# Will this change to a Trainium2 kernel pass its check?

The kernel runs 3 model parts in a row (gptneo, yuan, nllbd) on the 8 cores of one Trainium2 chip. It is written with Tile and Bass and kept as a source tree under src/, which a build step joins into one file. The check builds it, runs it in the instruction-level simulator with the race detector on, and compares the outputs with a reference. The source before the change passes.

## The change

~~~diff
--- a/src/common/layout.py
+++ b/src/common/layout.py
@@ -10,7 +10,7 @@
     "x1": (106 * K, 2 * K, "load", "norm"),
     "xn": (108 * K, 4 * K, "norm", "norm"),
     "h": (112 * K, 4 * K, "norm", "up"),
-    "hid": (116 * K, 2 * K, "up", "down"),
+    **{f"hid{m}": (116 * K + 256 * m, 256, "up", "down") for m in range(8)},
     "part": (118 * K, 4 * K, "down", "sum0"),
     **{f"w_{n}": (128 * K + 8 * K * i, 8 * K, "load", "qkv") for i, n in enumerate("qkv")},
     "y0_t": (112 * K, 4 * K, "qkv", "qkv"),
@@ -60,7 +60,7 @@
     "wf3_0": (170 * K, 2 * K, "part", "selfproj"),
     "wf3_1": (172 * K, 2 * K, "part", "selfproj"),
     "wf3_2": (174 * K, 2 * K, "part", "selfproj"),
-    "wf3_3": (158 * K, 2 * K, "ln2", "cross"),
+    "wf3_3": (158 * K, 2 * K, "crossfold", "cross"),
     "wf3_up": (40 * K, 8 * K, "crossout", "mlp"),
     "x_blk": (203 * K, 512, "load", "sum0"),
     "y0_blk": (203 * K + 512, 512, "sum0", "qkv"),
@@ -145,7 +145,7 @@
     "s3_1": (1, 1, "selfmix", "selfmix"),
     "p3_t": (2, 1, "selfmix", "selfmix"),
     "mix3": (3, 1, "selfmix", "selfmix"),
-    "fold_cq": (3, 1, "ln2", "ln2"),
+    "fold_cq": (3, 1, "crossfold", "crossfold"),
     "mem_t0": (0, 1, "memory", "memory"),
     "mem_t1": (1, 1, "memory", "memory"),
     "mem_t2": (2, 1, "memory", "memory"),
--- a/src/common/pipe.py
+++ b/src/common/pipe.py
@@ -1,25 +1,36 @@
 ENGINES = ("dve", "act")
+class Step:
+    def __init__(self, bank, fill, turn, empty, ready, out):
+        self.bank, self.fill, self.turn, self.empty, self.ready, self.out = bank, fill, turn, empty, ready, out
 class Pipe:
     def __init__(self, env, name, sets=2):
         self.env, self.name, self.runs = env, name, 0
         alloc = env.tc.alloc_semaphore
         self.sets = [{e: alloc(f"{name}_{e}{i}") for e in ("pe", *ENGINES)} for i in range(sets)]
-    def run(self, steps, reads, outs, empty_reads=()):
+    def run(self, steps, reads, empty_reads=()):
         nc, sem = self.env.nc, self.sets[self.runs % len(self.sets)]
         self.runs += 1
+        with self.env.tc.tile_critical(name=f"{self.name}{self.runs}", done=self._done(sem, steps, reads, empty_reads)):
+            for step in steps:
+                step.fill().then_inc(sem["pe"], 1)
+            seen = {0: -1, 1: -1}
+            for step in steps:
+                if step.ready > seen[step.turn]:
+                    (nc.scalar if step.turn else nc.vector).wait_ge(sem["pe"], step.ready + 1)
+                    seen[step.turn] = step.ready
+                step.empty().then_inc(sem[ENGINES[step.turn]], 1)
+    @staticmethod
+    def _done(sem, steps, reads, empty_reads):
         done = {(sem["pe"], len(steps)): [t[:] for t in reads]}
-        for turn, e in enumerate(ENGINES):
-            mine = [bank for bank, _, t, _, _ in steps if t == turn]
-            if mine:
-                tiles = {id(t): t for t in (*mine, *outs, *empty_reads)}
-                done[(sem[e], len(mine))] = [t[:] for t in tiles.values()]
-        with self.env.tc.tile_critical(name=f"{self.name}{self.runs}", done=done):
-            for _, fill, _, _, _ in steps:
-                fill().then_inc(sem["pe"], 1)
-            seen = {0: -1, 1: -1}
-            for _, _, turn, empty, ready in steps:
-                if ready > seen[turn]:
-                    (nc.scalar if turn else nc.vector).wait_ge(sem["pe"], ready + 1)
-                    seen[turn] = ready
-                empty().then_inc(sem[ENGINES[turn]], 1)
+        last, count = {}, {0: 0, 1: 0}
+        for step in steps:
+            count[step.turn] += 1
+            for tile in (step.bank, step.out):
+                last[id(tile), step.turn] = tile, count[step.turn]
+        for turn, n in count.items():
+            for tile in empty_reads if n else ():
+                last[id(tile), turn] = tile, n
+        for (_, turn), (tile, n) in last.items():
+            done.setdefault((sem[ENGINES[turn]], n), []).append(tile[:])
+        return done
 
--- a/src/gptneo/down.py
+++ b/src/gptneo/down.py
@@ -1,6 +1,6 @@
 from functools import partial
 from src.common.env import P
-from src.common.pipe import Pipe
+from src.common.pipe import Pipe, Step
 from src.common.turn import copy
 from src.gptneo.config import D, MT
 def run(env, hid):
@@ -9,7 +9,7 @@
     part = env.sbuf("part", [P, D])
     def matmul(n, m):
         w = env.w_down[m // 2][:, m % 2, n * 512 : (n + 1) * 512]
-        return nc.tensor.matmul(banks[n][:], hid[:, m, :], w, start=m == 0, stop=m == MT - 1)
+        return nc.tensor.matmul(banks[n][:], hid[m][:], w, start=m == 0, stop=m == MT - 1)
     def fill(n):
         for m in range(MT - 1 if n == 0 else 0):
             for each in range(4):
@@ -17,7 +17,7 @@
         return matmul(n, MT - 1)
     def empty(n):
         return copy(env, n, part[:, n * 512 : (n + 1) * 512], banks[n][:])
-    steps = [(banks[n], partial(fill, n), n % 2, partial(empty, n), n) for n in range(4)]
-    Pipe(env, "down", 1).run(steps, [*env.w_down, hid], [part])
+    steps = [Step(banks[n], partial(fill, n), n % 2, partial(empty, n), n, part) for n in range(4)]
+    Pipe(env, "down", 1).run(steps, [*env.w_down, *hid])
     return part
 
--- a/src/gptneo/up.py
+++ b/src/gptneo/up.py
@@ -1,11 +1,11 @@
 from functools import partial
 from src.common.env import ACT, P
-from src.common.pipe import Pipe
+from src.common.pipe import Pipe, Step
 from src.gptneo.config import KT, MT
 def run(env, k, h):
     nc = env.nc
     banks = [env.psum(f"up{b}", [P, MT // 2, P]) for b in range(2)]
-    hid = env.sbuf("hid", [P, MT, P])
+    hid = [env.sbuf(f"hid{m}", [P, P]) for m in range(MT)]
     bias = k.vecs1["gptneo_b_up"]
     def matmul(m, j):
         return nc.tensor.matmul(
@@ -19,10 +19,9 @@
         return matmul(m, KT - 1)
     def empty(m):
         return nc.scalar.activation(
-            out=hid[:, m, :], in_=banks[m // 4][:, m % 4, :], func=ACT.Gelu_apprx_tanh, bias=bias[:, m : m + 1]
+            out=hid[m][:], in_=banks[m // 4][:, m % 4, :], func=ACT.Gelu_apprx_tanh, bias=bias[:, m : m + 1]
         )
-    order = [(m, 4 * (m // 4) + 3) for m in range(MT)]
-    steps = [(banks[m // 4], partial(fill, m), 1, partial(empty, m), ready) for m, ready in order]
-    Pipe(env, "up", 1).run(steps, [*env.w_up, h], [hid], [k.vecs1.tile])
+    steps = [Step(banks[m // 4], partial(fill, m), 1, partial(empty, m), m // 4 * 4 + 3, hid[m]) for m in range(MT)]
+    Pipe(env, "up", 1).run(steps, [*env.w_up, h], [k.vecs1.tile])
     return hid
 
--- a/src/nllbd/cross.py
+++ b/src/nllbd/cross.py
@@ -2,14 +2,14 @@
 from src.nllbd import attend
 from src.nllbd import fold as folding
 from src.nllbd.config import KT
-def run(env, k, xch, res, mem):
-    w = folding.weights(env, "wf3_3", env.w_att[3], k.gains3["nllbd_g_c"])
+def fold(env, k):
+    env.w_cq3 = folding.weights(env, "wf3_3", env.w_att[3], k.gains3["nllbd_g_c"])
     k.bias_cq = k.stat[:, 47:48]
     row = k.gains3.raw[:, 3 * KT : 4 * KT]
-    add_bias = folding.biases(env, "fold_cq", [(env.w_att[3], 0)], row, k.vecs3["nllbd_b_cq"], k.bias_cq)
+    folding.biases(env, "fold_cq", [(env.w_att[3], 0)], row, k.vecs3["nllbd_b_cq"], k.bias_cq)()
+def run(env, k, xch, res, mem):
     h = attend.normed(env, k, [bank[:] for bank, _ in res], ("c_t0", "c_t1"))
-    add_bias()
-    q = attend.project_t(env, "cq", w, h)
+    q = attend.project_t(env, "cq", env.w_cq3, h)
     q_t = attend.queries(env, k, q, k.bias_cq)
     s = attend.scores(env, k, ("cs_0", "cs_1"), q_t, mem.k_t)
     warm(env, k, "warm_csoft", 4)
--- a/src/nllbd/weights.py
+++ b/src/nllbd/weights.py
@@ -30,10 +30,10 @@
 def second(env, arrived):
     env.stream.hold(arrived)
     env.w_o3.append(_rows_half(env, "w_o", "w_o3", 1))
+    _attention(env, "w_cq")
     outproj.load(env, 1)
 def third(env, arrived):
     env.stream.hold(arrived)
-    _attention(env, "w_cq")
     env.w_co3 = [_rows_half(env, "w_co", "w_co3", half) for half in range(2)]
     env.w_up3 = env.sbuf("w_up3", [P, KT, HID])
     env.stream.load(env.w_up3, _rows(env, "w_up"))
--- a/src/schedule.py
+++ b/src/schedule.py
@@ -33,13 +33,13 @@
             cache.turn(c)
         for c in range(6):
             vals.load(c)
-        warm(env, k, "warm_qkv", 20)
+        warm(env, k, "warm_qkv", 13)
         q = qkv.project(env, k, y0)
         qkv.scale(env, k, q)
         cache.turn(5)
         qkv.turn(env, k, q)
+        qkv.operand(env, k, q)
         cache.turn(6)
-        qkv.operand(env, k, q)
         nllbd_weights.memory(env)
         outproj.load(env, 0)
         for c in (6, 7):
@@ -75,6 +75,7 @@
         nllbd_weights.third(env, heads)
         env.stream.store(env.outs[1][:, 0:1024].rearrange("p (r f) -> p r f", f=128), y1)
         part1 = outproj.partial_sums(env, mix, 1)
+        cross.fold(env, k)
         warm(env, k, "warm_mix", 5)
         selfattn.finish(env, k, res, heads)
         sent1 = outproj.send(xch, part1, 1)
--- a/src/yuan/keys.py
+++ b/src/yuan/keys.py
@@ -1,6 +1,6 @@
 from functools import partial
 from src.common.env import BF16, P
-from src.common.pipe import Pipe
+from src.common.pipe import Pipe, Step
 from src.common.stream import SHORT
 from src.common.turn import copy
 from src.yuan.config import CHUNK, CHUNKS, E, G, SUB, U
@@ -24,8 +24,8 @@
         for i in range(CHUNK):
             n = c * CHUNK + i
             bank = self.env.psum(f"k_t{n % 4}", [P, G, U, SUB], BF16)
-            steps.append((bank, partial(self._fill, bank, c, i), ENGINES[n % 8], partial(self._empty, bank, k_t, n), i))
-        self.pipe.run(steps, [self.raw[c], self.k.ident], [k_t])
+            steps.append(Step(bank, partial(self._fill, bank, c, i), ENGINES[n % 8], partial(self._empty, bank, k_t, n), i, k_t))
+        self.pipe.run(steps, [self.raw[c], self.k.ident])
     def _fill(self, bank, c, i):
         for u in range(U):
             last = self.env.nc.tensor.transpose(bank[:, :, u, :], self.raw[c][:, i, u, :], self.k.ident[:])
--- a/src/yuan/outproj.py
+++ b/src/yuan/outproj.py
@@ -3,7 +3,7 @@
 from src.common.combine import sum_blocks
 from src.common.env import BF16, F32, P
 from src.common.norm import row_stats
-from src.common.pipe import Pipe
+from src.common.pipe import Pipe, Step
 from src.common.turn import copy
 from src.yuan.config import HEADS
 def load(env, half):
@@ -24,8 +24,8 @@
         return last
     def empty(n):
         return copy(env, n, part[:, n * 512 : (n + 1) * 512], banks[n][:])
-    steps = [(banks[n], partial(fill, n), n, partial(empty, n), n) for n in range(2)]
-    Pipe(env, f"yo{half}", 1).run(steps, [mix, w], [part])
+    steps = [Step(banks[n], partial(fill, n), n, partial(empty, n), n, part) for n in range(2)]
+    Pipe(env, f"yo{half}", 1).run(steps, [mix, w])
     return part
 def own_columns(env, y0):
     nc = env.nc
~~~

## Review

The diff moves the first stage of wf3_3 and fold_cq to a stage named crossfold and splits hid into eight slots in src/common/layout.py. Starting from that hunk: which tiles share the bytes 158 K to 160 K and 116 K to 118 K, and during which stages?

~~~text
$ cat -n src/common/layout.py | sed -n '1,80p'
1	K = 1024
2	STAGES = (
3	    "load", "norm", "up", "down", "keys0", "sum0", "keys1", "qkv", "rope", "keys2", "keys3", "probs", "values", "part", "memory", "sum1",
4	    "ln1", "self", "selfproj", "selfmix", "crossfold", "ln2", "cross", "crossmix", "crossout", "ln3", "mlp", "mlpout", "final",
5	)
6	BUFFERS = {
7	    **{f"g_up{i}": (8 * K * i, 8 * K, "load", "up") for i in range(4)},
8	    **{f"g_down{i}": (32 * K + 8 * K * i, 8 * K, "load", "down") for i in range(4)},
9	    "x0": (104 * K, 2 * K, "load", "norm"),
10	    "x1": (106 * K, 2 * K, "load", "norm"),
11	    "xn": (108 * K, 4 * K, "norm", "norm"),
12	    "h": (112 * K, 4 * K, "norm", "up"),
13	    "hid": (116 * K, 2 * K, "up", "down"),
14	    "part": (118 * K, 4 * K, "down", "sum0"),
15	    **{f"w_{n}": (128 * K + 8 * K * i, 8 * K, "load", "qkv") for i, n in enumerate("qkv")},
16	    "y0_t": (112 * K, 4 * K, "qkv", "qkv"),
17	    "sq_junk": (116 * K, 4 * K, "qkv", "qkv"),
18	    "qk_s": (136 * K, 2 * K, "rope", "keys3"),
19	    "qk_cos": (138 * K, 2 * K, "rope", "keys3"),
20	    "qk_sin": (140 * K, 2 * K, "rope", "keys3"),
21	    "qk_rot": (142 * K, 2 * K, "rope", "keys3"),
22	    **{f"k_raw{i}": (152 * K + 8 * K * i, 8 * K, "load", "keys0") for i in range(3)},
23	    **{f"k_raw{i}": (56 * K - 8 * K * (i - 3), 8 * K, "keys0", "keys1") for i in (3, 4)},
24	    **{f"k_raw{i}": (152 * K + 8 * K * (i - 5), 8 * K, "sum0", "keys3" if i == 7 else "keys2") for i in (5, 6, 7)},
25	    **{f"k_t{i}": (64 * K + 8 * K * i, 8 * K, "keys0" if i < 5 else "keys1" if i < 6 else "keys2", "keys3") for i in range(8)},
26	    "s_t": (112 * K, 1 * K, "probs", "probs"),
27	    "p": (113 * K, 1 * K, "probs", "probs"),
28	    "spread": (148 * K, 4 * K, "rope", "probs"),
29	    "p_blk": (118 * K, 4 * K, "probs", "values"),
30	    "zeros": (205 * K + 544, 1 * K, "load", "final"),
31	    **{f"v_raw{i}": (8 * K * i, 8 * K, "qkv", "values") for i in range(8)},
32	    **{f"w_o_{i}": (128 * K + 4 * K * i, 4 * K, "keys2", "crossout") for i in range(2)},
33	    "mix_t": (125 * K + 512, 512, "values", "crossout"),
34	    "yo_part0": (32 * K, 2 * K, "part", "sum1"),
35	    "yo_part1": (34 * K, 2 * K, "crossfold", "final"),
36	    **{f"w_o3_{i}": (64 * K + 8 * K * i, 8 * K, "values", "selfmix") for i in range(2)},
37	    **{f"w_co3_{i}": (80 * K + 8 * K * i, 8 * K, "part", "crossmix") for i in range(2)},
38	    "w_up3": (96 * K, 8 * K, "part", "mlp"),
39	    "w_down3": (104 * K, 8 * K, "part", "mlp"),
40	    **{f"w_att3_{i}": (136 * K + 2 * K * i, 2 * K, "values", "cross") for i in range(4)},
41	    **{f"w_att3_{i}": (160 * K + 2 * K * (i - 4), 2 * K, "keys3", "ln1") for i in (4, 5)},
42	    "mem": (152 * K, 6 * K, "keys3", "memory"),
43	    "mem_t": (118 * K, 6 * K, "memory", "ln1"),
44	    "kc_t": (124 * K, 768, "self", "cross"),
45	    "vc": (124 * K + 768, 768, "self", "crossmix"),
46	    "rows3": (164 * K, 6 * K, "probs", "final"),
47	    "xn3": (0, 2 * K, "self", "mlp"),
48	    "h3": (2 * K, 2 * K, "self", "mlp"),
49	    "q3_t": (4 * K, 256, "self", "cross"),
50	    "k3_t": (4 * K + 256, 256, "self", "self"),
51	    "v3": (4 * K + 512, 256, "self", "selfmix"),
52	    "mix3": (4 * K + 768, 256, "selfmix", "crossmix"),
53	    "p3": (5 * K, 3 * K, "self", "crossmix"),
54	    "pn3": (8 * K, 1536, "self", "crossmix"),
55	    "pt3": (10 * K, 1536, "selfmix", "crossmix"),
56	    "hid3": (12 * K, 1 * K, "mlp", "mlp"),
57	    "part3": (13 * K, 2 * K, "mlp", "final"),
58	    "blk3": (15 * K, 256, "final", "final"),
59	    "res_b": (16 * K, 2 * K, "mlp", "mlp"),
60	    "wf3_0": (170 * K, 2 * K, "part", "selfproj"),
61	    "wf3_1": (172 * K, 2 * K, "part", "selfproj"),
62	    "wf3_2": (174 * K, 2 * K, "part", "selfproj"),
63	    "wf3_3": (158 * K, 2 * K, "ln2", "cross"),
64	    "wf3_up": (40 * K, 8 * K, "crossout", "mlp"),
65	    "x_blk": (203 * K, 512, "load", "sum0"),
66	    "y0_blk": (203 * K + 512, 512, "sum0", "qkv"),
67	    "y0_own": (203 * K, 512, "qkv", "final"),
68	    "y1_blk0": (204 * K, 288, "sum1", "sum1"),
69	    "y1_blk1": (204 * K + 288, 256, "sum1", "final"),
70	    "v_new": (206 * K + 544, 1 * K, "qkv", "probs"),
71	    "q_bf": (144 * K, 512, "rope", "keys3"),
72	    "q_t": (204 * K + 544, 512, "qkv", "keys3"),
73	    "pv_new": (122 * K, 512, "probs", "values"),
74	    "dot_junk": (144 * K + 512, 512, "rope", "keys3"),
75	    "stat": (205 * K + 32, 256, "load", "final"),
76	    "rx_gptneo_parts": (176 * K, 4 * K, "load", "final"),
77	    "rx_gptneo_y": (180 * K, 4 * K, "load", "final"),
78	    "rx_yuan_parts0": (184 * K, 2 * K, "load", "final"),
79	    "rx_yuan_y0": (186 * K, 2 * K + 192, "load", "final"),
80	    "rx_yuan_parts1": (188 * K + 256, 2 * K, "load", "final"),
~~~

Bytes 158 K to 160 K belong to k_raw0 (to keys0) and k_raw5 (to keys2), and wf3_3 now starts at crossfold; 116 K to 118 K goes from hid to sq_junk at qkv. The diff changes the signature of Pipe.run, the type of hid and the w_att order: where in src/ are these used?

~~~text
$ grep -rnE 'Pipe\b|pipe\.run|\bhid\b|"hid|w_att\b|hid3|wf3_|fold_cq|bias_cq|gains3|_attention\(|w_att3|crossfold|\bstage\b' src
src/gptneo/down.py:3:from src.common.pipe import Pipe
src/gptneo/down.py:6:def run(env, hid):
src/gptneo/down.py:12:        return nc.tensor.matmul(banks[n][:], hid[:, m, :], w, start=m == 0, stop=m == MT - 1)
src/gptneo/down.py:21:    Pipe(env, "down", 1).run(steps, [*env.w_down, hid], [part])
src/gptneo/up.py:3:from src.common.pipe import Pipe
src/gptneo/up.py:8:    hid = env.sbuf("hid", [P, MT, P])
src/gptneo/up.py:22:            out=hid[:, m, :], in_=banks[m // 4][:, m % 4, :], func=ACT.Gelu_apprx_tanh, bias=bias[:, m : m + 1]
src/gptneo/up.py:26:    Pipe(env, "up", 1).run(steps, [*env.w_up, h], [hid], [k.vecs1.tile])
src/gptneo/up.py:27:    return hid
src/nllbd/selfattn.py:6:    gain = k.gains3["nllbd_g_a"]
src/nllbd/selfattn.py:7:    env.w_qkv3 = [fold.weights(env, f"wf3_{i}", env.w_att[i], gain) for i in range(3)]
src/nllbd/selfattn.py:9:    row = k.gains3.raw[:, KT : 2 * KT]
src/nllbd/selfattn.py:11:    fold.biases(env, "fold_qkv", [(w, 0) for w in env.w_att[0:3]], row, k.vecs3.tile[:, 0:3], k.bias_qkv)()
src/nllbd/cross.py:6:    w = folding.weights(env, "wf3_3", env.w_att[3], k.gains3["nllbd_g_c"])
src/nllbd/cross.py:7:    k.bias_cq = k.stat[:, 47:48]
src/nllbd/cross.py:8:    row = k.gains3.raw[:, 3 * KT : 4 * KT]
src/nllbd/cross.py:9:    add_bias = folding.biases(env, "fold_cq", [(env.w_att[3], 0)], row, k.vecs3["nllbd_b_cq"], k.bias_cq)
src/nllbd/cross.py:13:    q_t = attend.queries(env, k, q, k.bias_cq)
src/nllbd/mlp.py:7:    env.w_upf3 = env.sbuf("wf3_up", [P, KT, HID])
src/nllbd/mlp.py:9:        folding.rows(env, env.w_upf3, env.w_up3, k.gains3["nllbd_g_m"], j)
src/nllbd/mlp.py:11:    row = k.gains3.raw[:, 5 * KT : 6 * KT]
src/nllbd/mlp.py:20:    banks = [env.psum(f"hid3_{b}", [P, 2, P]) for b in range(2)]
src/nllbd/mlp.py:21:    hid = env.sbuf("hid3", [P, MT, P])
src/nllbd/mlp.py:34:            out=hid[:, m, :], in0=banks[m // 2][:, m % 2, :], scalar1=bias[:, m : m + 1], scalar2=0.0, op0=ALU.add,
src/nllbd/mlp.py:40:                out[c][:], hid[:, m, :], env.w_down3[:, m, c * 512 : (c + 1) * 512], start=False, stop=m == MT - 1
src/nllbd/memory.py:20:        nc.tensor.matmul(mem.kc[:], env.w_att[4][:, j, :], mem.turned[:, j, :], start=j == 0, stop=j == KT - 1)
src/nllbd/memory.py:24:                mem.vc[:, r, :], mem.turned[:, j, r * P : (r + 1) * P], env.w_att[5][:, j, :],
src/nllbd/weights.py:7:def _attention(env, *names):
src/nllbd/weights.py:10:        env.stream.load(env.w_att[i], _rows(env, name))
src/nllbd/weights.py:18:    k.gains3 = Gains(env, "gains3", [("nllbd_" + n, KT) for n in GAINS], queue)
src/nllbd/weights.py:23:    env.w_att = [env.sbuf(f"w_att3_{i}", [P, KT, P]) for i in range(len(ATT))]
src/nllbd/weights.py:26:    _attention(env, "w_ck", "w_cv")
src/nllbd/weights.py:28:    _attention(env, "w_q", "w_k", "w_v")
src/nllbd/weights.py:36:    _attention(env, "w_cq")
src/schedule.py:22:        hid = up.run(env, k, h)
src/schedule.py:23:        part = down.run(env, hid)
src/schedule.py:63:        k.gains3.finish()
src/common/pipe.py:2:class Pipe:
src/common/layout.py:4:    "ln1", "self", "selfproj", "selfmix", "crossfold", "ln2", "cross", "crossmix", "crossout", "ln3", "mlp", "mlpout", "final",
src/common/layout.py:13:    "hid": (116 * K, 2 * K, "up", "down"),
(62 lines in all)
~~~

The grep gave the users: the gptneo hid in up.py and down.py, handed over in schedule.py lines 22 and 23, w_att filled by index in weights.py, wf3_3 and fold_cq in cross.py. From the schedule.py hunks: where do selfattn.finish and cross.run stand?

~~~text
$ cat -n src/schedule.py | sed -n '12,91p'
12	        prologue.loads(env)
13	        for c in range(3):
14	            cache.load(c)
15	        qkv.loads(env)
16	        consts.own_columns(env, k)
17	        consts.build(env, k)
18	        prepare(env, k)
19	        h = prologue.norm(env, k)
20	        k.vecs1.finish(k)
21	        consts.trig(env, k)
22	        hid = up.run(env, k, h)
23	        part = down.run(env, hid)
24	        for c in (3, 4):
25	            cache.load(c)
26	        parts = combine.send(env, xch, part)
27	        for c in range(3):
28	            cache.turn(c)
29	        for c in (5, 6, 7):
30	            cache.load(c)
31	        y0 = combine.total(env, k, xch, parts)
32	        for c in (3, 4):
33	            cache.turn(c)
34	        for c in range(6):
35	            vals.load(c)
36	        warm(env, k, "warm_qkv", 20)
37	        q = qkv.project(env, k, y0)
38	        qkv.scale(env, k, q)
39	        cache.turn(5)
40	        qkv.turn(env, k, q)
41	        cache.turn(6)
42	        qkv.operand(env, k, q)
43	        nllbd_weights.memory(env)
44	        outproj.load(env, 0)
45	        for c in (6, 7):
46	            vals.load(c)
47	        outproj.own_columns(env, y0)
48	        probs.prepare(env, k)
49	        sc = scores.Scores(env, q, cache)
50	        for c in range(6):
51	            sc.chunk(c)
52	        cache.turn(7)
53	        qkv.new_token(env, k, q)
54	        for c in (6, 7):
55	            sc.chunk(c)
56	        nllbd_weights.first(env)
57	        env.stream.store(env.outs[0][:, :], y0[:].rearrange("p r f -> p (r f)"))
58	        p = probs.run(env, k, q, sc.s_t)
59	        nllbd_weights.small(env, k)
60	        mix = vals.run(p)
61	        part0 = outproj.partial_sums(env, mix, 0)
62	        sent0 = outproj.send(xch, part0, 0)
63	        k.gains3.finish()
64	        selfattn.fold_weights(env, k)
65	        k.vecs3.finish(k)
66	        mem = memory.turn(env, k)
67	        y1, stats = outproj.total(env, k, xch, sent0, 0)
68	        selfattn.fold_biases(env, k)
69	        memory.keys_values(env, k, mem)
70	        warm(env, k, "warm_ln1", 6)
71	        nllbd_weights.second(env, xch.rx["yuan_y0"])
72	        h = selfattn.norm(env, k, y1, stats)
73	        memory.store(env, k, mem)
74	        res, heads = selfattn.run(env, k, xch, y1, h)
75	        nllbd_weights.third(env, heads)
76	        env.stream.store(env.outs[1][:, 0:1024].rearrange("p (r f) -> p r f", f=128), y1)
77	        part1 = outproj.partial_sums(env, mix, 1)
78	        warm(env, k, "warm_mix", 5)
79	        selfattn.finish(env, k, res, heads)
80	        sent1 = outproj.send(xch, part1, 1)
81	        warm(env, k, "warm_ln2", 7)
82	        heads = cross.run(env, k, xch, res, mem)
83	        nllbd_weights.fourth(env, heads)
84	        mlp.fold(env, k)
85	        warm(env, k, "warm_cmix", 5)
86	        cross.finish(env, k, res, heads)
87	        warm(env, k, "warm_ln3", 7)
88	        h = mlp.norm(env, k, res)
89	        y1b, _ = outproj.total(env, k, xch, sent1, 1)
90	        part = mlp.run(env, k, res, h)
91	        parts = xch.scatter("nllbd_parts", part[:])
~~~

schedule.py places cross.run at line 82 and selfattn.finish at line 79, so the diff's cross.fold is issued before finish, whereas STAGES puts crossfold after selfmix. Following fold_cq in the layout.py hunk: which banks do fold_cq, mix3 and yo tiles share?

~~~text
$ cat -n src/common/layout.py | sed -n '81,160p'
81	    "rx_yuan_y1": (190 * K + 256, 2 * K, "load", "final"),
82	    "rx_nllbd_self": (192 * K + 256, 2 * K, "load", "final"),
83	    "rx_nllbd_cross": (194 * K + 256, 2 * K, "load", "final"),
84	    "rx_nllbd_parts": (196 * K + 256, 2 * K, "load", "final"),
85	    "rx_nllbd_y": (198 * K + 256, 2 * K, "load", "final"),
86	    "ident": (200 * K + 256, 256, "load", "final"),
87	    "ident_f": (200 * K + 512, 512, "load", "final"),
88	    "ident_8": (205 * K + 288, 256, "load", "final"),
89	    "ones": (201 * K, 256, "load", "final"),
90	    "ones_8": (201 * K + 256, 256, "load", "final"),
91	    "causal": (201 * K + 512, 256, "load", "final"),
92	    "place": (201 * K + 768, 32, "load", "probs"),
93	    "vecs1": (201 * K + 800, 32, "load", "up"),
94	    "vecs3": (201 * K + 832, 64, "load", "final"),
95	    "gains": (202 * K, 192, "load", "final"),
96	    "gains3": (202 * K + 192, 192, "load", "final"),
97	    "trig": (202 * K + 384, 512, "load", "rope"),
98	    "row_down": (122 * K, 512, "load", "sum0"),
99	    "vec_rows1": (122 * K + 512, 256, "load", "load"),
100	    "gains_b": (122 * K + 768, 96, "load", "load"),
101	    "trig_b": (123 * K, 256, "load", "load"),
102	    "vec_rows3": (148 * K, 256, "values", "part"),
103	    "gains3_b": (207 * K + 544, 96, "probs", "ln3"),
104	}
105	BANKS = {
106	    "vec_t1": (2, 1, "load", "load"),
107	    "trig_t": (3, 1, "load", "load"),
108	    "vec_t3": (0, 1, "part", "part"),
109	    "x_t0": (0, 1, "norm", "norm"),
110	    "x_t1": (1, 1, "norm", "norm"),
111	    "up0": (2, 1, "up", "up"),
112	    "up1": (3, 1, "up", "up"),
113	    **{f"down{i}": (4 + i, 1, "down", "down") for i in range(4)},
114	    **{f"k_t{i}": (4 + i, 1, "keys0", "keys3") for i in range(4)},
115	    "y0": (0, 1, "sum0", "sum0"),
116	    "h_t0": (0, 1, "qkv", "qkv"),
117	    "h_t1": (1, 1, "qkv", "qkv"),
118	    "qk": (2, 1, "qkv", "rope"),
119	    "v": (3, 1, "qkv", "keys3"),
120	    "q_t": (0, 1, "rope", "rope"),
121	    "s_t": (0, 1, "keys2", "probs"),
122	    "s": (1, 1, "probs", "probs"),
123	    **{f"p_t{i}": ((4, 5, 6, 7)[i], 1, "probs", "probs") for i in range(4)},
124	    "mix": (3, 1, "values", "part"),
125	    "yo0": (4, 1, "part", "part"),
126	    "yo1": (5, 1, "part", "part"),
127	    "yo2": (0, 1, "crossfold", "crossfold"),
128	    "yo3": (1, 1, "crossfold", "crossfold"),
129	    "mem_t0": (0, 1, "memory", "memory"),
130	    "mem_t1": (1, 1, "memory", "memory"),
131	    "mem_t2": (4, 1, "memory", "memory"),
132	    "kc": (5, 1, "ln2", "cross"),
133	    "vc": (2, 1, "ln2", "cross"),
134	    "y1": (3, 1, "sum1", "sum1"),
135	    "res0": (6, 1, "selfmix", "mlp"),
136	    "res1": (7, 1, "selfmix", "mlp"),
137	    "res2": (5, 1, "selfmix", "mlp"),
138	    "fold_qkv": (2, 1, "ln1", "ln1"),
139	    "x3_t0": (0, 1, "self", "self"),
140	    "x3_t1": (1, 1, "self", "self"),
141	    "q3": (2, 1, "selfproj", "selfproj"),
142	    "k3": (3, 1, "selfproj", "selfproj"),
143	    "v3": (4, 1, "selfproj", "selfproj"),
144	    "s3_0": (0, 1, "selfmix", "selfmix"),
145	    "s3_1": (1, 1, "selfmix", "selfmix"),
146	    "p3_t": (2, 1, "selfmix", "selfmix"),
147	    "mix3": (3, 1, "selfmix", "selfmix"),
148	    "fold_cq": (3, 1, "ln2", "ln2"),
149	    "mem_t0": (0, 1, "memory", "memory"),
150	    "mem_t1": (1, 1, "memory", "memory"),
151	    "mem_t2": (2, 1, "memory", "memory"),
152	    "kc": (6, 1, "ln1", "self"),
153	    "vc": (7, 1, "ln1", "self"),
154	    "c_t0": (2, 1, "cross", "cross"),
155	    "c_t1": (3, 1, "cross", "cross"),
156	    "cq": (4, 1, "cross", "cross"),
157	    "cs_0": (2, 1, "crossmix", "crossmix"),
158	    "cs_1": (3, 1, "crossmix", "crossmix"),
159	    "cp_t": (4, 1, "crossmix", "crossmix"),
160	    "cmix": (0, 1, "crossmix", "crossmix"),
~~~

Bank 3 holds v, mix, y1, k3 (selfproj), mix3 (selfmix), then fold_cq and c_t1 (cross); yo2 and yo3 already sit at crossfold on banks 0 and 1. From BUFFERS, BANKS and STAGES: which src/ code turns stages into allocations or dependencies?

~~~text
$ grep -rnE 'STAGES|BUFFERS|BANKS|def sbuf|def psum|add_dep|tile_release|"mix3|mix3|w_co3|heads|tile_critical|tc\.|wf3_0|p3_t' src
src/nllbd/selfattn.py:35:    p_t = attend.probabilities(env, k, s, "p3_t")
src/nllbd/selfattn.py:36:    mixed = attend.mix(env, k, "mix3", p_t, v, k.bias_qkv[:, 2:3])
src/nllbd/selfattn.py:38:def finish(env, k, res, heads):
src/nllbd/selfattn.py:39:    attend.add_output(env, k, res, heads, env.w_o3, k.rows3[:, 0, :])
src/nllbd/cross.py:19:def finish(env, k, res, heads):
src/nllbd/cross.py:20:    attend.add_output(env, k, res, heads, env.w_co3, k.rows3[:, 1, :])
src/nllbd/weights.py:37:    env.w_co3 = [_rows_half(env, "w_co", "w_co3", half) for half in range(2)]
src/nllbd/attend.py:61:    out = env.sbuf("mix3", [P, P])
src/schedule.py:8:    with env.tc.manual_schedule(), exchange.Exchange(env) as xch:
src/schedule.py:74:        res, heads = selfattn.run(env, k, xch, y1, h)
src/schedule.py:75:        nllbd_weights.third(env, heads)
src/schedule.py:79:        selfattn.finish(env, k, res, heads)
src/schedule.py:82:        heads = cross.run(env, k, xch, res, mem)
src/schedule.py:83:        nllbd_weights.fourth(env, heads)
src/schedule.py:86:        cross.finish(env, k, res, heads)
src/common/arena.py:1:from src.common.layout import BANKS, BUFFERS, STAGES
src/common/arena.py:5:    order = {s: i for i, s in enumerate(STAGES)}
src/common/arena.py:6:    rows = [("sbuf", n, *r) for n, r in BUFFERS.items()] + [("psum", n, *r) for n, r in BANKS.items()]
src/common/arena.py:16:        self._sbuf = stack.enter_context(tc.sbuf_pool(name="arena", bufs=1))
src/common/arena.py:17:        self._psum = stack.enter_context(tc.psum_pool(name="banks", bufs=1))
src/common/arena.py:18:    def sbuf(self, name, shape, dtype):
src/common/arena.py:19:        at, size = BUFFERS[name][:2]
src/common/arena.py:25:    def psum(self, name, shape, dtype):
src/common/arena.py:26:        bank = BANKS[name][0]
src/common/pipe.py:5:        alloc = env.tc.alloc_semaphore
src/common/pipe.py:16:        with self.env.tc.tile_critical(name=f"{self.name}{self.runs}", done=done):
src/common/stream.py:5:        self.tc, self.nc = tc, tc.nc
src/common/stream.py:6:        self.sems = [tc.alloc_semaphore(f"stream{i}") for i in range(RING)]
src/common/stream.py:14:        with self.tc.tile_critical(name=f"load{self.count}", done={(sem, 16 * len(pairs)): [tile[:]]}):
src/common/stream.py:20:        sem = self.tc.alloc_semaphore(f"small{self.groups}")
src/common/stream.py:22:        with self.tc.tile_critical(name=f"small{self.groups}", done={(sem, 16 * len(pairs)): [tile[:]]}):
src/common/layout.py:2:STAGES = (
src/common/layout.py:6:BUFFERS = {
src/common/layout.py:37:    **{f"w_co3_{i}": (80 * K + 8 * K * i, 8 * K, "part", "crossmix") for i in range(2)},
src/common/layout.py:52:    "mix3": (4 * K + 768, 256, "selfmix", "crossmix"),
src/common/layout.py:60:    "wf3_0": (170 * K, 2 * K, "part", "selfproj"),
src/common/layout.py:105:BANKS = {
src/common/layout.py:146:    "p3_t": (2, 1, "selfmix", "selfmix"),
src/common/layout.py:147:    "mix3": (3, 1, "selfmix", "selfmix"),
src/common/env.py:14:        self.tc, self.nc, self.ins, self.outs = tc, tc.nc, ins, outs
(47 lines in all)
~~~

Arena.py turns the tables into tiles and lines 19 and 26 look a name up in BUFFERS and in BANKS. The diff's dict of hid0 to hid7 yields a key hid3, and line 56 of layout.py sets hid3 again at 12 K. In arena.py: what is checked on overlap and size?

~~~text
$ cat -n src/common/arena.py | sed -n '1,50p'
1	from src.common.layout import BANKS, BUFFERS, STAGES
2	BANK = 2048
3	SIZE = {"float32": 4, "bfloat16": 2}
4	def check():
5	    order = {s: i for i, s in enumerate(STAGES)}
6	    rows = [("sbuf", n, *r) for n, r in BUFFERS.items()] + [("psum", n, *r) for n, r in BANKS.items()]
7	    for i, (kind, name, at, size, first, last) in enumerate(rows):
8	        assert order[first] <= order[last], name
9	        for kind2, name2, at2, size2, first2, last2 in rows[:i]:
10	            bytes_meet = kind == kind2 and at < at2 + size2 and at2 < at + size
11	            lives_meet = order[first] <= order[last2] and order[first2] <= order[last]
12	            assert not (bytes_meet and lives_meet), f"{name} and {name2} share {kind} bytes while both live"
13	class Arena:
14	    def __init__(self, tc, stack):
15	        check()
16	        self._sbuf = stack.enter_context(tc.sbuf_pool(name="arena", bufs=1))
17	        self._psum = stack.enter_context(tc.psum_pool(name="banks", bufs=1))
18	    def sbuf(self, name, shape, dtype):
19	        at, size = BUFFERS[name][:2]
20	        need = SIZE[dtype.name] if hasattr(dtype, "name") else 4
21	        for n in shape[1:]:
22	            need *= n
23	        assert need <= size, f"{name} needs {need} bytes, the plan has {size}"
24	        return self._sbuf.tile(list(shape), dtype, name=name, tag=name, offset=at)
25	    def psum(self, name, shape, dtype):
26	        bank = BANKS[name][0]
27	        return self._psum.tile(list(shape), dtype, name=name, tag=name, offset=bank * BANK)
~~~

The earlier grep showed w_up passed to the up Pipe as a read, and hid3 as the name of a tile in mlp.py line 21; the diff gives up.py a tile of that name too. In src/gptneo/up.py: in which order do the matmuls read w_up and which of them stand before and after the emptying of m equal to 3?

~~~text
$ cat -n src/gptneo/up.py | sed -n '1,30p'
1	from functools import partial
2	from src.common.env import ACT, P
3	from src.common.pipe import Pipe
4	from src.gptneo.config import KT, MT
5	def run(env, k, h):
6	    nc = env.nc
7	    banks = [env.psum(f"up{b}", [P, MT // 2, P]) for b in range(2)]
8	    hid = env.sbuf("hid", [P, MT, P])
9	    bias = k.vecs1["gptneo_b_up"]
10	    def matmul(m, j):
11	        return nc.tensor.matmul(
12	            banks[m // 4][:, m % 4, :], env.w_up[j // 4][:, j % 4, m * P : (m + 1) * P], h[:, j, :],
13	            start=j == 0 and m % 4 == 0, stop=j == KT - 1, skip_group_check=True,
14	        )
15	    def fill(m):
16	        for j in range(KT - 1 if m == 0 else 0):
17	            for each in range(MT):
18	                matmul(each, j)
19	        return matmul(m, KT - 1)
20	    def empty(m):
21	        return nc.scalar.activation(
22	            out=hid[:, m, :], in_=banks[m // 4][:, m % 4, :], func=ACT.Gelu_apprx_tanh, bias=bias[:, m : m + 1]
23	        )
24	    order = [(m, 4 * (m // 4) + 3) for m in range(MT)]
25	    steps = [(banks[m // 4], partial(fill, m), 1, partial(empty, m), ready) for m, ready in order]
26	    Pipe(env, "up", 1).run(steps, [*env.w_up, h], [hid], [k.vecs1.tile])
27	    return hid
~~~

Arena.py lines 4 to 12 check only table rows, and up.py reads its columns of every w_up tile for each m inside one critical section; hid3 lands at 12 K, inside g_up1 (8 K to 16 K). From arena.py line 24: how does the library's tile call treat an offset that overlaps a tile still in use?

~~~text
$ grep -rnE 'offset: |overlap|def tile\(|released tile|after release|tag.*shape|deadlock|def _release|is_released' lib/concourse/tile.py
(library or docs, not printed)
~~~

That grep did not show how overlaps are treated; it pointed to lib/concourse/tile.py line 1581 for tile. From that pointer: what does tile say of an explicit offset?

~~~text
$ cat -n lib/concourse/tile.py | sed -n '1581,1660p'
(library or docs, not printed)
~~~

In the pages of docs/: what do they state on tiles placed at an offset by hand?

~~~text
$ grep -rnE 'offset=|explicit offset|overlapping|stale|cycle|released' docs
(library or docs, not printed)
~~~

Line 1581 of tile.py is the single-tile form, without an offset; docs/SKILL.md line 167 names pool.tile with offset for tiles that are not live together, but gives no rule. From that name: where does the library state what a placed tile waits for?

~~~text
$ grep -rnE 'placed (tile|at)|share (its )?bytes|same bytes|pool\.tile\([^)]*offset|offset:? ?(int|Optional).*None|byte offset.*pool|overlapp?(s|ing)? .*(tile|slot)' lib/concourse
(library or docs, not printed)
~~~

The grep pointed to lib/concourse/tile_rust.pyi line 128 for the offset of a pool tile, among other lines; it stated no rule itself. From that pointer: does a tile placed by offset wait for an overlapping tile's earlier accesses only, or for its release?

~~~text
$ cat -n lib/concourse/tile_rust.pyi | sed -n '112,191p'
(library or docs, not printed)
~~~

The stub lines 112 to 191 did not show what a tile placed by offset waits for; they gave the signature only. Closed by lines: the w_att index order (weights.py lines 7 to 10), and table overlap for wf3_3 and fold_cq. Open: the rule for a placed tile, fold.py, the new order of qkv.operand, and the counts in Pipe. Does the name hid3 stop the build?

## Verdict

1. The change splits hid into hid0 to hid7, makes Pipe report each output at its own count, moves the w_cq load, cross fold and qkv.operand, and shortens a warm-up.
2. Before, hid lay at 116 K (layout.py line 13), clear of every g_up tile. The expansion now creates the key hid3, but layout.py line 56 sets the same key later, at 12 K for mlp. Python keeps the later value, so arena.py lines 19 and 24 place hid[3] of up.py at 12 K.
3. g_up1 covers 8 K to 16 K through stage up (line 7). arena.py lines 4 to 12 see one row, with stage mlp, so check stays silent; line 23 accepts 256 bytes in 1 K.
4. up.py allocates hid before its Pipe section, and that one section reads env.w_up and writes hid[3]. If a placed tile must wait for the release of the older tile, the section waits for g_up1, which is released only after the section: a cycle. The rule was not found in the library lines read, so this step is likely, not shown.
5. A plain overwrite looks harmless: if g_up1 is w_up[1], 12 K is its row j%4 = 2, m = 0, read before the fourth fill that ready 3 awaits.
6. wf3_3 (158 K) and fold_cq (bank 3) meet no live table row. fold.py, the qkv.operand order and the stream queue remain open, weighed lower. The slot cycle weighs most: deadlock.

Forecast: deadlock.

## The check

~~~text
tile_stack_gptneo_yuan_nllbd.py: 36 modules, 1331 lines
E   concourse.bass_interp.DeadlockException: Deadlock detected!
E   Tile k_raw3_529 (needed by I-2650, InstRemoteWaitInc from src/common/stream.py:14) is waiting for a slot of tag 'k_raw3' (without tag= or offset=, a tile's tag is its name) of pool 'arena' (bufs=1); live tiles on the bytes of that tag's free slots: g_down3_185.
E   Tile hid3_323 (needed by I-2607, InstRemoteWaitInc from src/common/pipe.py:13) is waiting for a slot of tag 'hid3' (without tag= or offset=, a tile's tag is its name) of pool 'arena' (bufs=1); live tiles on the bytes of that tag's free slots: g_up1_155.
E   If tiles on the same bytes must be live at the same time, give one of them other bytes, for example with offset= or a larger ring window.
Core 0 deadlocked waiting for tile slot k_raw3_529 (space=SB, bytes=1048576, tag=Some("k_raw3_arena_95")) in I-2650
Core 0 deadlocked waiting for tile slot hid3_323 (space=SB, bytes=131072, tag=Some("hid3_arena_95")) in I-2607
(cores stuck: [0]; every core's waits and its program are in check.log)
1 failed
~~~

## Finding the cause

The output answers yes: hid3_323 waits for g_up1_155, needed by an instruction of pipe.py line 13, and k_raw3_529 waits for g_down3_185. Which further blocked instructions does check.log list, and what stands ahead of them?

~~~text
$ grep -rnE 'I-2607|I-2650|hid3|g_up1_155|g_down3_185|waiting for|blocked' check.log
2:Core 0, ins I-2608, InstRemoteWaitInc from src/common/pipe.py:13 deadlocked waiting for instruction I-2607, InstRemoteWaitInc from src/common/pipe.py:13 to start in instruction I-2608
3:Core 0, ins I-2609, InstRemoteWaitInc from src/common/pipe.py:13 deadlocked waiting for instruction I-2608, InstRemoteWaitInc from src/common/pipe.py:13 to start in instruction I-2609
4:Core 0, ins I-2610, InstRemoteWaitInc from src/common/pipe.py:13 deadlocked waiting for instruction I-2609, InstRemoteWaitInc from src/common/pipe.py:13 to start in instruction I-2610
5:Core 0, ins I-2611, InstRemoteWaitInc from src/common/pipe.py:13 deadlocked waiting for instruction I-2610, InstRemoteWaitInc from src/common/pipe.py:13 to start in instruction I-2611
6:Core 0, ins I-2612, InstRemoteWaitInc from src/common/pipe.py:13 deadlocked waiting for instruction I-2611, InstRemoteWaitInc from src/common/pipe.py:13 to start in instruction I-2612
7:Core 0, ins I-2613, InstRemoteWaitInc from src/common/pipe.py:13 deadlocked waiting for instruction I-2612, InstRemoteWaitInc from src/common/pipe.py:13 to start in instruction I-2613
8:Core 0, ins I-2614, InstRemoteWaitInc from src/common/pipe.py:13 deadlocked waiting for instruction I-2613, InstRemoteWaitInc from src/common/pipe.py:13 to start in instruction I-2614
9:Core 0, ins I-2615, InstRemoteWaitInc from src/common/pipe.py:13 deadlocked waiting for instruction I-2614, InstRemoteWaitInc from src/common/pipe.py:13 to start in instruction I-2615
10:Core 0, ins I-2616, InstRemoteWaitInc from src/common/pipe.py:13 deadlocked waiting for instruction I-2615, InstRemoteWaitInc from src/common/pipe.py:13 to start in instruction I-2616
11:Core 0, ins I-2617, InstRemoteWaitInc from src/common/pipe.py:13 deadlocked waiting for instruction I-2616, InstRemoteWaitInc from src/common/pipe.py:13 to start in instruction I-2617
12:Core 0, ins I-2618, InstRemoteWaitInc from src/common/pipe.py:13 deadlocked waiting for instruction I-2617, InstRemoteWaitInc from src/common/pipe.py:13 to start in instruction I-2618
13:Core 0, ins I-2619, InstNoOp from src/common/pipe.py:13 deadlocked waiting for instruction I-2607, InstRemoteWaitInc from src/common/pipe.py:13 to start in instruction I-2619
14:Core 0, ins I-2619, InstNoOp from src/common/pipe.py:13 deadlocked waiting for instruction I-2615, InstRemoteWaitInc from src/common/pipe.py:13 to start in instruction I-2619
15:Core 0, ins I-2619, InstNoOp from src/common/pipe.py:13 deadlocked waiting for instruction I-2612, InstRemoteWaitInc from src/common/pipe.py:13 to start in instruction I-2619
16:Core 0, ins I-2619, InstNoOp from src/common/pipe.py:13 deadlocked waiting for instruction I-2609, InstRemoteWaitInc from src/common/pipe.py:13 to start in instruction I-2619
17:Core 0, ins I-2619, InstNoOp from src/common/pipe.py:13 deadlocked waiting for instruction I-2617, InstRemoteWaitInc from src/common/pipe.py:13 to start in instruction I-2619
[cut]
~~~

Which lines of src/ now hold a tile name that begins with hid?

~~~text
$ grep -rnE 'hid[0-9{]|"hid' src
src/gptneo/up.py:8:    hid = [env.sbuf(f"hid{m}", [P, P]) for m in range(MT)]
src/nllbd/mlp.py:20:    banks = [env.psum(f"hid3_{b}", [P, 2, P]) for b in range(2)]
src/nllbd/mlp.py:21:    hid = env.sbuf("hid3", [P, MT, P])
src/common/layout.py:13:    **{f"hid{m}": (116 * K + 256 * m, 256, "up", "down") for m in range(8)},
src/common/layout.py:56:    "hid3": (12 * K, 1 * K, "mlp", "mlp"),
src/common/layout.py:165:    "hid3_0": (2, 1, "mlp", "mlp"),
src/common/layout.py:166:    "hid3_1": (3, 1, "mlp", "mlp"),
~~~

The review left fold.py open as a hazard of the new cross.fold. From cross.py, which calls folding.weights and folding.biases: what do these two functions write and read, on which engines, and does the bias tile they fill bear on any name in the failing output?

~~~text
$ cat -n src/nllbd/fold.py | sed -n '1,50p'
1	from src.common.env import ACT, ALU, P
2	from src.nllbd.config import KT
3	def weights(env, name, w, gain):
4	    n = w.shape[2]
5	    out = env.sbuf(name, [P, KT, n])
6	    env.nc.gpsimd.tensor_tensor(out=out[:], in0=w[:], in1=gain.unsqueeze(2).to_broadcast([P, KT, n]), op=ALU.mult)
7	    return out
8	def rows(env, out, w, gain, j):
9	    env.nc.scalar.activation(out=out[:, j, :], in_=w[:, j, :], func=ACT.Copy, scale=gain[:, j : j + 1])
10	def biases(env, bank, pairs, row, old, new):
11	    acc = env.psum(bank, [P, len(pairs)])
12	    for i, (w, c) in enumerate(pairs):
13	        for j in range(KT):
14	            env.nc.tensor.matmul(acc[:, i : i + 1], w[:, j, c : c + P], row[:, j : j + 1], start=j == 0, stop=j == KT - 1)
15	    return lambda: env.nc.vector.tensor_tensor(out=new, in0=acc[:], in1=old, op=ALU.add)
~~~

Check.log shows the wait instructions of a section at pipe.py line 13 queue behind I-2607, which needs hid3_323; layout.py lines 13 and 56 make the key hid3 twice and fold.py names none of the failing tiles. The patch gives the eight gptneo tiles their own prefix; does the build then complete and the run agree with the reference?

The message names hid3_323, needed by the section at pipe.py line 13, waiting for g_up1_155 on the same bytes. The changed layout.py line 13 expands to hid0 to hid7, and line 56 then sets hid3 again, at 12 K, so the dict keeps 12 K with stage mlp. In arena.py lines 19 and 24 the hid3 tile of up.py line 8 is therefore placed inside g_up1, 8 K to 16 K, and arena.check sees one row and no clash. The up section reads w_up and writes hid[3], so it waits for the release of g_up1, which its own reads hold back. The k_raw3_529 wait on g_down3_185 likely follows, as down comes after up. The change of line 13 set it off.

~~~diff
--- a/src/common/layout.py
+++ b/src/common/layout.py
@@ -10,7 +10,7 @@
     "x1": (106 * K, 2 * K, "load", "norm"),
     "xn": (108 * K, 4 * K, "norm", "norm"),
     "h": (112 * K, 4 * K, "norm", "up"),
-    **{f"hid{m}": (116 * K + 256 * m, 256, "up", "down") for m in range(8)},
+    **{f"g_hid{m}": (116 * K + 256 * m, 256, "up", "down") for m in range(8)},
     "part": (118 * K, 4 * K, "down", "sum0"),
     **{f"w_{n}": (128 * K + 8 * K * i, 8 * K, "load", "qkv") for i, n in enumerate("qkv")},
     "y0_t": (112 * K, 4 * K, "qkv", "qkv"),
--- a/src/gptneo/up.py
+++ b/src/gptneo/up.py
@@ -5,7 +5,7 @@
 def run(env, k, h):
     nc = env.nc
     banks = [env.psum(f"up{b}", [P, MT // 2, P]) for b in range(2)]
-    hid = [env.sbuf(f"hid{m}", [P, P]) for m in range(MT)]
+    hid = [env.sbuf(f"g_hid{m}", [P, P]) for m in range(MT)]
     bias = k.vecs1["gptneo_b_up"]
     def matmul(m, j):
         return nc.tensor.matmul(
~~~

The build should no longer report hid3 or g_up1, since g_hid3 lies at 116 K plus 768 bytes, and the wait of k_raw3 on g_down3 likely vanishes with it. The run then likely passes; the part least certain is the new order of qkv.operand and of the cross fold, which was not followed to the end.

~~~text
tile_stack_gptneo_yuan_nllbd.py: 36 modules, 1331 lines
Relative error of output 0 in the simulator: 2.730e-03
Relative error of output 1 in the simulator: 4.047e-03
Relative error of output 2 in the simulator: 6.751e-03
1 passed
~~~

The fix was run again with one part left out at a time (lines of the changed kernel):
- src/common/layout.py:13: needed; without it: E   KeyError: 'g_hid0'
- src/gptneo/up.py:8: needed; without it: E   KeyError: 'hid0'

## Why

In src/common/layout.py the changed line 13 makes the keys hid0 to hid7, and line 56 sets hid3 again, at 12 K. The dict keeps the later value, so the gptneo hid3 tile of up.py fell inside g_up1 (8 K to 16 K); arena.check saw one hid3 row. The up section reads w_up, likely the g_up tiles, and writes hid3; its wait at pipe.py line 13 needed hid3_323, which had no slot while g_up1_155 was live, so it held back its own reads. Renaming the gptneo tiles g_hid0 to g_hid7 made the check pass. The k_raw3_529 wait went too, but no run isolates it.

With a gptneo hid key overwritten by a later row and its tile on a live g_up tile, the build deadlocked; with separate keys and gptneo hid clear of the g_up tiles, the check passed.

Read before the verdict: src/common/layout.py:1-80, src/schedule.py:12-91, src/common/layout.py:81-160, src/common/arena.py:1-50, src/gptneo/up.py:1-30, lib/concourse/tile.py:1581-1660, lib/concourse/tile_rust.pyi:112-191.
